# Will this change to a Trainium2 kernel pass its check?

The kernel runs 3 model parts in a row (dcn, ernie, nllbd) on the 8 cores of one Trainium2 chip. It is written with Tile and Bass and kept as a source tree under src/, which a build step joins into one file. The check builds it, runs it in the instruction-level simulator with the race detector on, and compares the outputs with a reference. The source before the change passes.

## The change

~~~diff
--- a/src/common/kit.py
+++ b/src/common/kit.py
@@ -17,7 +17,7 @@
         self.model.bank_of = self.arena.bank_of
         self.flags: set[str] = set()
         self.chain = None
-        self.left: dict[str, float] = {}
+        self.ranks: dict[str, int] = {}
         self.stream, self.pipeline = Stream(self, loads), Pipeline(self)
         self.sb, self.ring = self.arena.sb, self.arena.ring
         self.exchanges: dict[str, float] = {}
@@ -35,7 +35,7 @@
         self.log.append((stage, self.model.now))
         self.stream.pump()
     def stage(self, name: str, groups):
-        self.chain.left = self.left.get(name, self.chain.left)
+        self.chain.rank = self.ranks.get(name, self.chain.rank)
         self.enter(name)
         yield from groups
         self.flags.add(name)
--- a/src/common/weave.py
+++ b/src/common/weave.py
@@ -9,9 +9,8 @@
         except StopIteration as end:
             return end.value
 class Chain:
-    def __init__(self, name: str, groups):
-        self.name, self.groups, self.done, self.group = name, groups, False, None
-        self.left = 0.0
+    def __init__(self, name: str, groups, rank: int):
+        self.name, self.groups, self.rank, self.done, self.group = name, groups, rank, False, None
     def trace(self) -> None:
         self.group = next(self.groups, None)
         self.done = self.group is None
@@ -28,13 +27,13 @@
     for chain in chains:
         trace(chain)
     while any(not c.done for c in chains):
-        waiting = sorted(((c.start(model, kit.flags), -c.left, i) for i, c in enumerate(chains) if not c.done))
-        start, left, i = waiting[0]
+        waiting = sorted(((c.start(model, kit.flags), -c.rank, i) for i, c in enumerate(chains) if not c.done))
+        start, rank, i = waiting[0]
         chain = chains[i]
         assert start < float("inf"), [(c.name, c.group) for c in chains]
         engine, *rest = chain.group
         if engine != AFTER:
-            rivals = [w for w in waiting if w[1] < left and chains[w[2]].group[0] != AFTER]
+            rivals = [w for w in waiting if w[1] < rank and chains[w[2]].group[0] != AFTER]
             for other_start, _, j in sorted(rivals, key=lambda w: w[1]):
                 patience = min(PATIENCE, rest[0]) if chains[j].group[0] == engine else SAME
                 if other_start < start + patience:
--- a/src/plan.py
+++ b/src/plan.py
@@ -6,21 +6,21 @@
 from src.nllbd import plan as nllbd
 LONG = [
     ("dcn.in", 0, 8), ("dcn.c0", 8, 13), ("dcn.d1", 12, 22), ("dcn.d2", 21, 36), ("dcn.c1", 25, 36),
-    ("dcn.d3", 35, 40), ("dcn.c2", 39, 52), ("ernie.norm", 51, 63), ("nllbd.mem", 60, 66), ("ernie.qkv.a", 63, 75),
-    ("ernie.attn.a", 72, 79), ("ernie.o.a", 76, 82), ("ernie.x1.a", 79, 94), ("ernie.up.a", 91, 117),
-    ("ernie.down.a", 114, 123), ("ernie.out.a", 120, 131), ("nllbd.in", 128, 150), ("nllbd.qkv", 147, 152),
-    ("nllbd.attn", 149, 156), ("nllbd.o", 153, 179), ("nllbd.cq", 176, 187), ("nllbd.cattn", 184, 192),
-    ("nllbd.co", 189, 202), ("nllbd.up", 199, 208), ("nllbd.down", 205, 211), ("nllbd.out", 208, 214),
-    ("end", 214, 214),
+    ("dcn.d3", 35, 40), ("dcn.c2", 39, 52), ("ernie.norm", 51, 63), ("nllbd.mem", 60, 66), ("ernie.qkv.a", 63, 79),
+    ("ernie.attn.a", 76, 87), ("ernie.o.a", 84, 92), ("ernie.x1.a", 89, 101), ("ernie.up.a", 98, 125),
+    ("ernie.down.a", 122, 131), ("ernie.out.a", 128, 138), ("nllbd.in", 135, 155), ("nllbd.qkv", 152, 157),
+    ("nllbd.attn", 154, 160), ("nllbd.o", 157, 169), ("nllbd.cq", 166, 174), ("nllbd.cattn", 171, 179),
+    ("nllbd.co", 176, 189), ("nllbd.up", 186, 194), ("nllbd.down", 191, 199), ("nllbd.out", 196, 217),
+    ("end", 204, 217),
 ]
 HEAVY = [
-    ("ernie.attn.e", 74, 88), ("ernie.attn.b", 85, 104), ("ernie.attn.c", 101, 123), ("ernie.x1.b", 120, 146),
-    ("ernie.x1.c", 143, 175), ("ernie.out.b", 172, 197), ("ernie.out.c", 194, 217), ("end.fill", 214, 214),
+    ("ernie.attn.e", 69, 84), ("ernie.attn.b", 81, 116), ("ernie.attn.c", 113, 131), ("ernie.x1.b", 128, 140),
+    ("ernie.x1.c", 137, 183), ("ernie.out.b", 180, 207), ("ernie.out.c", 204, 207), ("end.fill", 204, 217),
 ]
 LIGHT = [
-    ("nllbd.ckv", 83, 84), ("ernie.qkv.e", 63, 77), ("ernie.qkv.b", 74, 97), ("ernie.qkv.c", 94, 104),
-    ("ernie.o.b", 101, 119), ("ernie.o.c", 116, 146), ("ernie.up.b", 143, 169), ("ernie.down.b", 166, 175),
-    ("ernie.up.c", 172, 185), ("ernie.down.c", 182, 214),
+    ("nllbd.ckv", 81, 82), ("ernie.qkv.e", 63, 72), ("ernie.qkv.b", 69, 92), ("ernie.qkv.c", 89, 116),
+    ("ernie.o.b", 113, 131), ("ernie.o.c", 128, 140), ("ernie.up.b", 137, 174), ("ernie.down.b", 171, 183),
+    ("ernie.up.c", 180, 203), ("ernie.down.c", 200, 217),
 ]
 STAGES = [Stage(*s, chain) for chain, stages in enumerate((LONG, HEAVY, LIGHT)) for s in stages]
 FIRST, LAST = "dcn.in", "end"
--- a/src/schedule.py
+++ b/src/schedule.py
@@ -21,13 +21,10 @@
     "ernie.hT.all.a": 8.5, "ernie.osum.in.a": 6.0, "ernie.h2T.all.a": 6.0, "ernie.part.in.a": 5.0,
     "nllbd.in": 5.0, "nllbd.mix.own": 4.5, "nllbd.mix.cross": 4.5, "nllbd.part.in": 4.0,
 }
-LEFT = {
-    "ernie.norm": 200, "nllbd.mem": 90, "ernie.qkv.a": 100, "ernie.attn.a": 99, "ernie.o.a": 98, "ernie.x1.a": 78, "ernie.up.a": 70,
-    "ernie.out.a": 60, "nllbd.in": 56, "nllbd.qkv": 48, "nllbd.attn": 46, "nllbd.o": 38, "nllbd.cq": 33, "nllbd.cattn": 30,
-    "nllbd.co": 22, "nllbd.up": 18, "nllbd.down": 14, "nllbd.out": 7,
-    "ernie.attn.e": 95, "ernie.attn.b": 94, "ernie.attn.c": 85, "ernie.x1.b": 75, "ernie.x1.c": 60, "ernie.out.b": 20, "ernie.out.c": 14,
-    "nllbd.ckv": 40, "ernie.qkv.e": 96, "ernie.qkv.b": 97, "ernie.qkv.c": 90, "ernie.o.b": 84, "ernie.o.c": 72, "ernie.up.b": 54,
-    "ernie.down.b": 44, "ernie.up.c": 38, "ernie.down.c": 30,
+RANKS = {
+    **{f"ernie.{name}": 8 for name in ("attn.e", "attn.b", "attn.c", "x1.b", "x1.c", "out.b", "out.c")},
+    **{f"ernie.{name}": 6 for name in ("qkv.e", "qkv.b", "qkv.c", "o.b", "o.c")},
+    **{name: 3 for name in ("nllbd.ckv", "ernie.up.b", "ernie.down.b", "ernie.up.c", "ernie.down.c")},
 }
 def run(tc, ins, outs) -> None:
     with tc.sbuf_pool(name="sbuf", bufs=1) as sbuf, tc.psum_pool(name="psum", bufs=1) as psum, tc.manual_schedule():
@@ -38,13 +35,11 @@
         with exchange.opened(kit, landings) as kit.net:
             dcn(kit)
             kit.exchanges, kit.outputs = EXCHANGES, make_outputs(kit)
-            kit.left = LEFT
-            weave(kit, [Chain("long", long_chain(kit)), Chain("heavy", heavy_chain(kit)), Chain("light", light_chain(kit))])
+            kit.ranks = RANKS
+            weave(kit, [Chain("long", long_chain(kit), 5), Chain("heavy", heavy_chain(kit), 8), Chain("light", light_chain(kit), 6)])
             kit.enter("end.fill")
-            kit.outputs["out1.c"].send()
-            kit.outputs["out1.c"].own()
+            kit.outputs["out1.c"].finish(fence=True)
             nllbd_leave.finish(kit)
-            kit.outputs["out1.c"].finish(fence=True)
         kit.enter("end")
         print("LOG", kit.model.free[PE], [(n, round(t, 1)) for n, t in kit.log])
 def make_outputs(kit) -> dict:
@@ -136,6 +131,7 @@
 def heavy_chain(kit):
     low, stage, landed = kit.ring(0, 3), kit.stage, kit.net.landed
     rings = kit.ring(0, 2), kit.ring(2, 1), kit.ring(2, 1)
+    yield AFTER, "ernie.qkv.a"
     yield AFTER, "ernie.qkv.e"
     yield from stage("ernie.attn.e", attention.attend(kit, "e", (1,), *rings))
     yield AFTER, "ernie.qkv.b"
@@ -155,6 +151,9 @@
     for name in ("out1.e", "out1.b"):
         kit.outputs[name].finish()
     yield from stage("ernie.out.c", ernie_leave.run(kit, low, C))
+    yield POOL, 0.1
+    kit.outputs["out1.c"].send()
+    kit.outputs["out1.c"].own()
 def light_chain(kit):
     ring, stage, landed = kit.ring(3, 3), kit.stage, kit.net.landed
     yield AFTER, "nllbd.mem"
~~~

## Review

The diff adds a wait of the heavy chain on flag ernie.qkv.a, moves the out1.c send into the heavy chain and replaces priorities by ranks. What do the chains in src/schedule.py build, and in which order do they take rings, flags and tiles?

~~~text
$ cat -n src/schedule.py | sed -n '28,107p'
28	    "ernie.attn.e": 95, "ernie.attn.b": 94, "ernie.attn.c": 85, "ernie.x1.b": 75, "ernie.x1.c": 60, "ernie.out.b": 20, "ernie.out.c": 14,
29	    "nllbd.ckv": 40, "ernie.qkv.e": 96, "ernie.qkv.b": 97, "ernie.qkv.c": 90, "ernie.o.b": 84, "ernie.o.c": 72, "ernie.up.b": 54,
30	    "ernie.down.b": 44, "ernie.up.c": 38, "ernie.down.c": 30,
31	}
32	def run(tc, ins, outs) -> None:
33	    with tc.sbuf_pool(name="sbuf", bufs=1) as sbuf, tc.psum_pool(name="psum", bufs=1) as psum, tc.manual_schedule():
34	        kit = Kit(tc, ins, outs, sbuf, psum, plan.STAGES, plan.slots(), plan.loads())
35	        kit.vec = Vectors(kit, plan.GROUPS)
36	        landings = {name: kit.sb(name)[:] for name in plan.LANDINGS}
37	        landings |= {name: outputs.landing(kit, name, *sizes) for name, sizes in OUTPUTS.items()}
38	        with exchange.opened(kit, landings) as kit.net:
39	            dcn(kit)
40	            kit.exchanges, kit.outputs = EXCHANGES, make_outputs(kit)
41	            kit.left = LEFT
42	            weave(kit, [Chain("long", long_chain(kit)), Chain("heavy", heavy_chain(kit)), Chain("light", light_chain(kit))])
43	            kit.enter("end.fill")
44	            kit.outputs["out1.c"].send()
45	            kit.outputs["out1.c"].own()
46	            nllbd_leave.finish(kit)
47	            kit.outputs["out1.c"].finish(fence=True)
48	        kit.enter("end")
49	        print("LOG", kit.model.free[PE], [(n, round(t, 1)) for n, t in kit.log])
50	def make_outputs(kit) -> dict:
51	    y0, ya, yb, yc = (kit.sb(name) for name in ("dcn.y", "ernie.y.a", "ernie.y.b", "ernie.y.c"))
52	    half, out = SHARE // 2, lambda name, *args, **more: outputs.Output(kit, name, *args, **more)
53	    every = [
54	        out("out0", y0[:], 0, 0, blocks=4, pieces=4),
55	        out("out1.a", ya[:], 1, 0, part=(1, 2)),
56	        out("out1.e", yb[:half, :], 1, 0, part=(0, 2)),
57	        out("out1.b", yb[half:, :], 1, 1),
58	        out("out1.c", yc[:], 1, 2),
59	    ]
60	    return {o.name: o for o in every}
61	def dcn(kit) -> None:
62	    consts.make(kit)
63	    dcn_enter.load(kit)
64	    kit.enter("dcn.in")
65	    warm(kit, 38)
66	    turns = kit.ring(2, 4)
67	    dcn_enter.turned(kit, turns, 0)
68	    kit.enter("dcn.c0")
69	    tiles = cross.start(kit, kit.ring(0, 2))
70	    dcn_enter.turned(kit, turns, 1)
71	    dcn_enter.own_channels(kit)
72	    kit.vec.turn("dcn.cols", kit.ring(6, 1))
73	    cross.run(kit, 0, tiles)
74	    kit.enter("dcn.d1")
75	    deep.first(kit, kit.ring(2, 4))
76	    kit.enter("dcn.d2")
77	    sums = deep.start_second(kit, kit.ring(2, 2))
78	    kit.enter("dcn.c1")
79	    cross.run(kit, 1, pairs.banks(kit.ring(0, 2), 4))
80	    deep.second(kit, sums)
81	    kit.enter("dcn.d3")
82	    sums = deep.last(kit, kit.ring(4, 4))
83	    kit.enter("dcn.c2")
84	    tail.cross(kit, kit.ring(0, 4))
85	    tail.norm(kit)
86	    rope.double(kit)
87	    warm(kit, 22)
88	    kit.vec.turn("ernie.cols", kit.ring(3, 1))
89	    kit.model.reset()
90	    tail.finish(kit, sums)
91	def long_chain(kit):
92	    high, stage, landed = kit.ring(6, 2), kit.stage, kit.net.landed
93	    y0, y1a = kit.outputs["out0"], kit.outputs["out1.a"]
94	    kit.hooks = {
95	        "ernie.osum.in.a": [lambda: ernie_enter.gather(kit, 2)],
96	        "ernie.h2T.all.a": [lambda: y0.send(1)],
97	        "nllbd.in": [lambda: y0.send(1)],
98	        "nllbd.mix.own": [lambda: y0.send(2), lambda: y1a.send(1)],
99	    }
100	    yield from stage("ernie.norm", ernie_enter.run(kit, kit.ring(0, 4)))
101	    yield from rope.tables(kit, kit.ring(2, 2))
102	    yield PE, 0.2
103	    kit.vec.turn("nllbd.turned", kit.ring(7, 1))
104	    yield from stage("nllbd.mem", memory.turned(kit, kit.ring(0, 2)))
105	    yield from stage("ernie.qkv.a", qkv.run(kit, high, QUERIES["a"]))
106	    yield from stage("ernie.attn.a", attention.attend(kit, "a", (0,), high, high, high))
107	    yield from stage("ernie.o.a", oproj.run(kit, high, A))
~~~

The heavy chain hunks start near line 136 of src/schedule.py in the diff. Which stages do the heavy and light chains run, on which rings, and after which flags?

~~~text
$ cat -n src/schedule.py | sed -n '108,187p'
108	    yield from stage("ernie.x1.a", oproj.norm(kit, high, A))
109	    yield PE, 0.2
110	    kit.vec.turn("nllbd.norms", high)
111	    yield from stage("ernie.up.a", mlp.up(kit, high, A))
112	    yield from stage("ernie.down.a", mlp.down(kit, high, A))
113	    y0.own()
114	    yield from stage("ernie.out.a", ernie_leave.run(kit, high, A))
115	    yield from stage("nllbd.in", nllbd_enter.send(kit))
116	    yield from nllbd_enter.begin(kit)
117	    yield from narrow.norm(kit, high, kit.sb("nllbd.in"), "a", parts=2)
118	    yield from stage("nllbd.qkv", narrow.qkv(kit, high))
119	    yield from stage("nllbd.attn", attend.own(kit, high))
120	    banks = yield from residual.begin(kit, high, "o")
121	    yield from stage("nllbd.o", residual.run(kit, banks, "o", kit.sb("nllbd.in")))
122	    yield from stage("nllbd.cq", narrow.norm(kit, high, kit.sb("nllbd.x"), "c"))
123	    yield from narrow.cross_q(kit, high)
124	    yield AFTER, "nllbd.ckv"
125	    yield from stage("nllbd.cattn", attend.cross(kit, high))
126	    banks = yield from residual.begin(kit, high, "co")
127	    yield from stage("nllbd.co", residual.run(kit, banks, "co", kit.sb("nllbd.x")))
128	    yield from stage("nllbd.up", narrow.norm(kit, high, kit.sb("nllbd.x"), "m"))
129	    yield from nllbd_mlp.up(kit, high)
130	    yield from stage("nllbd.down", nllbd_mlp.down(kit, high))
131	    y0.finish()
132	    y1a.own()
133	    y1a.finish()
134	    ps = yield from nllbd_leave.begin(kit, high)
135	    yield from stage("nllbd.out", nllbd_leave.run(kit, ps))
136	def heavy_chain(kit):
137	    low, stage, landed = kit.ring(0, 3), kit.stage, kit.net.landed
138	    rings = kit.ring(0, 2), kit.ring(2, 1), kit.ring(2, 1)
139	    yield AFTER, "ernie.qkv.e"
140	    yield from stage("ernie.attn.e", attention.attend(kit, "e", (1,), *rings))
141	    yield AFTER, "ernie.qkv.b"
142	    yield from stage("ernie.attn.b", attention.attend(kit, "b", (2, 3), *rings))
143	    yield AFTER, "ernie.qkv.c"
144	    yield from stage("ernie.attn.c", attention.attend(kit, "c", (4, 5), *rings))
145	    for c in (B, C):
146	        yield from landed(f"ernie.osum.in.{c.name}")
147	        yield from stage(f"ernie.x1.{c.name}", oproj.norm(kit, low, c))
148	    yield from landed("ernie.part.in.b")
149	    yield from stage("ernie.out.b", ernie_leave.run(kit, low, B))
150	    for name in ("out1.e", "out1.b"):
151	        yield POOL, 0.1
152	        kit.outputs[name].send()
153	        kit.outputs[name].own()
154	    yield from landed("ernie.part.in.c")
155	    for name in ("out1.e", "out1.b"):
156	        kit.outputs[name].finish()
157	    yield from stage("ernie.out.c", ernie_leave.run(kit, low, C))
158	def light_chain(kit):
159	    ring, stage, landed = kit.ring(3, 3), kit.stage, kit.net.landed
160	    yield AFTER, "nllbd.mem"
161	    yield from stage("ernie.qkv.e", qkv.run(kit, ring, QUERIES["e"]))
162	    for name in "bc":
163	        yield from landed(f"ernie.hT.all.{name}")
164	        yield from stage(f"ernie.qkv.{name}", qkv.run(kit, ring, QUERIES[name]))
165	        if name == "b":
166	            yield from stage("nllbd.ckv", memory.products(kit, ring))
167	    for c in (B, C):
168	        yield AFTER, f"ernie.attn.{c.name}"
169	        yield from stage(f"ernie.o.{c.name}", oproj.run(kit, ring, c))
170	    for c in (B, C):
171	        yield from landed(f"ernie.h2T.all.{c.name}")
172	        yield from stage(f"ernie.up.{c.name}", mlp.up(kit, ring, c))
173	        yield from stage(f"ernie.down.{c.name}", mlp.down(kit, ring, c))
~~~

From the diff's file src/common/weave.py: how is the next group chosen?

~~~text
$ cat -n src/common/weave.py | sed -n '1,60p'
1	from src.common.model import is_ap
2	AFTER = "after"
3	PATIENCE = 0.3
4	SAME = 0.12
5	def straight(groups):
6	    while True:
7	        try:
8	            next(groups)
9	        except StopIteration as end:
10	            return end.value
11	class Chain:
12	    def __init__(self, name: str, groups):
13	        self.name, self.groups, self.done, self.group = name, groups, False, None
14	        self.left = 0.0
15	    def trace(self) -> None:
16	        self.group = next(self.groups, None)
17	        self.done = self.group is None
18	    def start(self, model, flags: set) -> float:
19	        engine, *rest = self.group
20	        if engine == AFTER:
21	            return 0.0 if rest[0] in flags else float("inf")
22	        return max([model.free[engine]] + [model.when_written(x) if is_ap(x) else x.when_free(model) for x in rest[1:]])
23	def weave(kit, chains: list[Chain]) -> None:
24	    model = kit.model
25	    def trace(chain: Chain) -> None:
26	        kit.chain = chain
27	        chain.trace()
28	    for chain in chains:
29	        trace(chain)
30	    while any(not c.done for c in chains):
31	        waiting = sorted(((c.start(model, kit.flags), -c.left, i) for i, c in enumerate(chains) if not c.done))
32	        start, left, i = waiting[0]
33	        chain = chains[i]
34	        assert start < float("inf"), [(c.name, c.group) for c in chains]
35	        engine, *rest = chain.group
36	        if engine != AFTER:
37	            rivals = [w for w in waiting if w[1] < left and chains[w[2]].group[0] != AFTER]
38	            for other_start, _, j in sorted(rivals, key=lambda w: w[1]):
39	                patience = min(PATIENCE, rest[0]) if chains[j].group[0] == engine else SAME
40	                if other_start < start + patience:
41	                    start, chain = other_start, chains[j]
42	                    break
43	            model.now = start
44	        trace(chain)
~~~

The plan in src/plan.py was changed in the diff and feeds Kit through plan.STAGES, plan.slots and plan.loads at line 34 of src/schedule.py. Which stage spans does it hold?

~~~text
$ cat -n src/plan.py | sed -n '1,80p'
1	from dataclasses import replace
2	from src.common import consts
3	from src.common.arena import Stage
4	from src.dcn import plan as dcn
5	from src.ernie import plan as ernie
6	from src.nllbd import plan as nllbd
7	LONG = [
8	    ("dcn.in", 0, 8), ("dcn.c0", 8, 13), ("dcn.d1", 12, 22), ("dcn.d2", 21, 36), ("dcn.c1", 25, 36),
9	    ("dcn.d3", 35, 40), ("dcn.c2", 39, 52), ("ernie.norm", 51, 63), ("nllbd.mem", 60, 66), ("ernie.qkv.a", 63, 75),
10	    ("ernie.attn.a", 72, 79), ("ernie.o.a", 76, 82), ("ernie.x1.a", 79, 94), ("ernie.up.a", 91, 117),
11	    ("ernie.down.a", 114, 123), ("ernie.out.a", 120, 131), ("nllbd.in", 128, 150), ("nllbd.qkv", 147, 152),
12	    ("nllbd.attn", 149, 156), ("nllbd.o", 153, 179), ("nllbd.cq", 176, 187), ("nllbd.cattn", 184, 192),
13	    ("nllbd.co", 189, 202), ("nllbd.up", 199, 208), ("nllbd.down", 205, 211), ("nllbd.out", 208, 214),
14	    ("end", 214, 214),
15	]
16	HEAVY = [
17	    ("ernie.attn.e", 74, 88), ("ernie.attn.b", 85, 104), ("ernie.attn.c", 101, 123), ("ernie.x1.b", 120, 146),
18	    ("ernie.x1.c", 143, 175), ("ernie.out.b", 172, 197), ("ernie.out.c", 194, 217), ("end.fill", 214, 214),
19	]
20	LIGHT = [
21	    ("nllbd.ckv", 83, 84), ("ernie.qkv.e", 63, 77), ("ernie.qkv.b", 74, 97), ("ernie.qkv.c", 94, 104),
22	    ("ernie.o.b", 101, 119), ("ernie.o.c", 116, 146), ("ernie.up.b", 143, 169), ("ernie.down.b", 166, 175),
23	    ("ernie.up.c", 172, 185), ("ernie.down.c", 182, 214),
24	]
25	STAGES = [Stage(*s, chain) for chain, stages in enumerate((LONG, HEAVY, LIGHT)) for s in stages]
26	FIRST, LAST = "dcn.in", "end"
27	GROUPS = [*dcn.GROUPS, *ernie.GROUPS, *nllbd.GROUPS]
28	LANDING = "dcn.in"
29	LANDINGS = [s.name for s in (*dcn.landings(LANDING), *ernie.landings(LANDING), *nllbd.landings(LANDING))]
30	def slots():
31	    shared = [*consts.slots(FIRST, LAST, "ernie.qkv.c", "ernie.norm"), *(slot for group in GROUPS for slot in group.slots())]
32	    return shared + dcn.slots() + dcn.landings(LANDING) + ernie.slots() + ernie.landings(LANDING) + nllbd.slots() + nllbd.landings(LANDING)
33	def loads():
34	    d, e, n = dcn.loads(), ernie.loads(), nllbd.loads()
35	    held = lambda event, *groups: [replace(load, after=event) for group in groups for load in group]
36	    return [
37	        *d["c0"], *d["cols"],
38	        *held("dcn.x", d["d1"][:1]), *d["d1"][1:], *d["d2"][:1], *d["c1"], *d["d2"][1:], *d["d3"], *d["rows"][:1], *d["c2"], *d["rows"][1:],
39	        *e["cols"], *e["rope"], *n["vectors"][:1], *n["vectors"][2:], *e["heads"], *n["memory"],
40	        *held("ernie.hT.all.a", e["out"], n["vectors"][1:2], e["up"], e["down"]),
41	        *held("ernie.osum.in.a", n["narrow"][:2]),
42	        *held("ernie.h2T.all.a", n["narrow"][2:], n["own"]),
43	        *held("nllbd.in", n["cross"]),
44	        *held("nllbd.mix.own", n["mlp"]),
45	    ]
~~~

The plan and the stages name ernie stages a, e, b and c. Which lines in src/ name ernie.qkv, ernie.attn or ernie.out stages, so that spans of tiles tied to them can be followed?

~~~text
$ grep -rnE 'ernie\.(qkv|attn|out)|"end|end\.fill|nllbd\.out"' src
src/ernie/plan.py:27:    first_mix = {"a": "ernie.attn.a", "b": "ernie.attn.e", "c": "ernie.attn.c"}[c.name]
src/ernie/plan.py:42:        Slot(at("y"), (c.share, D), BF16, at("out"), "end" if c is A else "end.fill"),
src/ernie/plan.py:45:    out = [Slot(f"ernie.hT.all.{name}", (P, CORES, KD, SHARE), BF16, born, f"ernie.qkv.{last}") for name, last in zip("abc", "ebc")]
src/ernie/plan.py:55:    qkv, attn = "ernie.qkv.c", "ernie.attn.c"
src/ernie/plan.py:59:        *(Slot(f"ernie.hT.{name}", (P, KD, SHARE), BF16, "ernie.norm", "ernie.attn.a") for name in "abc"[:PARTS]),
src/ernie/plan.py:76:        Slot("ernie.qT", (P, HEADS, TOKENS), BF16, "ernie.qkv.a", attn),
src/ernie/plan.py:77:        Slot("ernie.kT", (P, TOKENS), BF16, "ernie.qkv.a", attn),
src/ernie/plan.py:78:        Slot("ernie.v", (P, BLOCKS, P), BF16, "ernie.qkv.a", attn),
src/nllbd/plan.py:8:    Group("nllbd.norms", {**{f"nllbd_{v}_{n}": D for n in "acm" for v in "gb"}, "nllbd_b_up": HIDDEN}, "ernie.qkv.a", "ernie.up.a", "nllbd.up"),
src/nllbd/plan.py:23:        Slot("nllbd.x", (TOKENS, D), F32, "nllbd.o", "nllbd.out"),
src/nllbd/plan.py:37:        Slot("nllbd.part", (TOKENS, D), BF16, "nllbd.down", "nllbd.out"),
src/nllbd/plan.py:38:        Slot("nllbd.last", (TOKENS, P), BF16, "nllbd.out", "end"),
src/nllbd/plan.py:45:        Slot("nllbd.part.in", (TOKENS, CORES, P), BF16, born, "nllbd.out"),
src/nllbd/plan.py:46:        Slot("nllbd.last.all", (TOKENS, CORES, P), BF16, born, "end"),
src/schedule.py:25:    "ernie.norm": 200, "nllbd.mem": 90, "ernie.qkv.a": 100, "ernie.attn.a": 99, "ernie.o.a": 98, "ernie.x1.a": 78, "ernie.up.a": 70,
src/schedule.py:26:    "ernie.out.a": 60, "nllbd.in": 56, "nllbd.qkv": 48, "nllbd.attn": 46, "nllbd.o": 38, "nllbd.cq": 33, "nllbd.cattn": 30,
src/schedule.py:27:    "nllbd.co": 22, "nllbd.up": 18, "nllbd.down": 14, "nllbd.out": 7,
src/schedule.py:28:    "ernie.attn.e": 95, "ernie.attn.b": 94, "ernie.attn.c": 85, "ernie.x1.b": 75, "ernie.x1.c": 60, "ernie.out.b": 20, "ernie.out.c": 14,
src/schedule.py:29:    "nllbd.ckv": 40, "ernie.qkv.e": 96, "ernie.qkv.b": 97, "ernie.qkv.c": 90, "ernie.o.b": 84, "ernie.o.c": 72, "ernie.up.b": 54,
src/schedule.py:43:            kit.enter("end.fill")
src/schedule.py:48:        kit.enter("end")
src/schedule.py:105:    yield from stage("ernie.qkv.a", qkv.run(kit, high, QUERIES["a"]))
src/schedule.py:106:    yield from stage("ernie.attn.a", attention.attend(kit, "a", (0,), high, high, high))
src/schedule.py:114:    yield from stage("ernie.out.a", ernie_leave.run(kit, high, A))
src/schedule.py:135:    yield from stage("nllbd.out", nllbd_leave.run(kit, ps))
src/schedule.py:139:    yield AFTER, "ernie.qkv.e"
src/schedule.py:140:    yield from stage("ernie.attn.e", attention.attend(kit, "e", (1,), *rings))
src/schedule.py:141:    yield AFTER, "ernie.qkv.b"
src/schedule.py:142:    yield from stage("ernie.attn.b", attention.attend(kit, "b", (2, 3), *rings))
src/schedule.py:143:    yield AFTER, "ernie.qkv.c"
src/schedule.py:144:    yield from stage("ernie.attn.c", attention.attend(kit, "c", (4, 5), *rings))
src/schedule.py:149:    yield from stage("ernie.out.b", ernie_leave.run(kit, low, B))
src/schedule.py:157:    yield from stage("ernie.out.c", ernie_leave.run(kit, low, C))
src/schedule.py:161:    yield from stage("ernie.qkv.e", qkv.run(kit, ring, QUERIES["e"]))
src/schedule.py:164:        yield from stage(f"ernie.qkv.{name}", qkv.run(kit, ring, QUERIES[name]))
src/schedule.py:168:        yield AFTER, f"ernie.attn.{c.name}"
src/dcn/plan.py:38:        Slot("dcn.y", (P, D), BF16, "dcn.c2", "end"),
src/plan.py:9:    ("dcn.d3", 35, 40), ("dcn.c2", 39, 52), ("ernie.norm", 51, 63), ("nllbd.mem", 60, 66), ("ernie.qkv.a", 63, 75),
src/plan.py:10:    ("ernie.attn.a", 72, 79), ("ernie.o.a", 76, 82), ("ernie.x1.a", 79, 94), ("ernie.up.a", 91, 117),
src/plan.py:11:    ("ernie.down.a", 114, 123), ("ernie.out.a", 120, 131), ("nllbd.in", 128, 150), ("nllbd.qkv", 147, 152),
(47 lines in all)
~~~

QUERIES at lines 105, 161 and 164 of src/schedule.py feeds qkv.run. Who writes the keys and values that attn.a and attn.e need, for parts a and e?

~~~text
$ cat -n src/ernie/qkv.py | sed -n '1,60p'
1	from src.common.dims import ACT, BF16, CORES, F32, KD, P, SHARE
2	from src.common.mm import busy, in_units, turn
3	from src.common.model import DVE, PE, SCALAR, Emptied
4	from src.ernie import rope
5	from src.ernie.config import HEADS, SCALE
6	def run(kit, ring, q):
7	    nc, wq, v, every = kit.nc, kit.sb("ernie.wq"), kit.sb("ernie.v"), kit.sb(f"ernie.hT.all.{'abc'[q.part]}")
8	    qT, kT, wide = kit.sb("ernie.qT"), kit.sb("ernie.kT"), SHARE * CORES
9	    all_cols = slice(q.part * wide, (q.part + 1) * wide)
10	    def of_keys(k: int):
11	        tokens = every[:, :, k, :]
12	        return tokens.rearrange("p r (e u) -> p e r u", e=2) if q.part == 0 else tokens
13	    def project(weight, rhs, n: int):
14	        ps = ring.next((P, n), F32)
15	        yield from in_units(nc, ps, ps[:], [(weight[:, k, :], rhs(k)) for k in range(KD)], n)
16	        return ps
17	    of_queries = lambda k: every[:, :, k, q.start : q.start + q.share]
18	    heads = [(wq[:, :, m * P : (m + 1) * P], of_queries, q.cols, qT[:, m, q.cols], SCALE) for m in range(HEADS)]
19	    keys = [(kit.sb("ernie.wk")[:], of_keys, all_cols, kT[:, all_cols], 1.0)]
20	    finish = None
21	    for i, (weight, rhs, cols, out, scale) in enumerate(keys * q.keys + heads):
22	        n = cols.stop - cols.start
23	        ps = yield from project(weight, rhs, n)
24	        raw = kit.sb(f"ernie.raw.{q.name}", i)[:, :n]
25	        yield SCALAR, 0.35, ps[:]
26	        nc.scalar.activation(out=raw, in_=ps[:], func=ACT.Copy, scale=scale)
27	        if finish:
28	            yield from finish
29	        yield DVE, 0.4, raw
30	        finish = rope.turn_pairs(kit, ring, raw, out, cols, q.name, 2 * i)
31	    if q.keys:
32	        vT = kit.sb(f"ernie.vT.{q.name}")
33	        ps = yield from project(kit.sb("ernie.wv")[:], of_keys, wide)
34	        yield SCALAR, 0.38, ps[:]
35	        nc.scalar.copy(out=vT[:], in_=ps[:])
36	    yield from finish
37	    if q.keys:
38	        back = ring.next((P, 2, P), BF16)
39	        yield PE, busy(2, P), Emptied(back), vT[:]
40	        for j in range(2):
41	            turn(kit, back[:, j, :], vT[:, j * P : (j + 1) * P], P)
42	        yield DVE, 0.3, back[:]
43	        nc.vector.tensor_copy(out=v[:, 2 * q.part : 2 * q.part + 2, :], in_=back[:])
~~~

The schedule passes QUERIES, A, B and C. Where in src/ are they defined, and where do the flags, kit.left, the arena's bytes and the outputs' finish, send and own live?

~~~text
$ grep -rnE 'QUERIES|^[ABC], |class (Arena|Stage|Slot|Output|Queries|Kit|Group|Stream|Pipeline|Model|Net)|def (send|own|finish|landed|enter|place|fence|pump|ready|attend)\b|\.left\b|\.rank|flags' src
src/ernie/config.py:26:A, B, C = Chunk("a", 0, 16), Chunk("b", 16, 48), Chunk("c", 64, 32)
src/ernie/config.py:29:class Queries:
src/ernie/config.py:39:QUERIES = {q.name: q for q in (Queries("a", 0, 0, 16, True), Queries("e", 0, 16, 16, False), Queries("b", 1, 0, 32, True), Queries("c", 2, 0, 32, True))}
src/ernie/rope.py:32:    def finish():
src/ernie/plan.py:6:from src.ernie.config import A, BLOCKS, C, CHUNKS, HEADS, HIDDEN, MINE, PARTS, QUERIES, TOKENS
src/ernie/plan.py:56:    out = [slot for q in QUERIES.values() for slot in query_slots(q)] + [slot for c in CHUNKS for slot in chunk_slots(c)]
src/ernie/attention.py:16:def attend(kit, name: str, blocks, for_scores, for_turns, for_mix):
src/nllbd/leave.py:16:    own = kit.sb("nllbd.x")[:, bass.ds(kit.rank_dve * P, P)]
src/nllbd/leave.py:23:def finish(kit) -> None:
src/nllbd/enter.py:4:def send(kit):
src/nllbd/attend.py:35:def own(kit, ring):
src/schedule.py:14:from src.ernie.config import A, B, C, QUERIES
src/schedule.py:41:            kit.left = LEFT
src/schedule.py:105:    yield from stage("ernie.qkv.a", qkv.run(kit, high, QUERIES["a"]))
src/schedule.py:161:    yield from stage("ernie.qkv.e", qkv.run(kit, ring, QUERIES["e"]))
src/schedule.py:164:        yield from stage(f"ernie.qkv.{name}", qkv.run(kit, ring, QUERIES[name]))
src/dcn/tail.py:35:def finish(kit, sums) -> None:
src/dcn/enter.py:7:    nc, pid, pid_act = kit.nc, kit.rank, kit.nc.scalar.partition_id()
src/common/model.py:21:class Model:
src/common/kit.py:8:class Kit:
src/common/kit.py:18:        self.flags: set[str] = set()
src/common/kit.py:20:        self.left: dict[str, float] = {}
src/common/kit.py:26:        self.rank = self.tc.nc.sync.partition_id()
src/common/kit.py:27:        self.parity = self.rank % 2
src/common/kit.py:28:        self.rank_dve = self.tc.nc.vector.partition_id()
src/common/kit.py:29:        self.parity_dve = self.rank_dve % 2
src/common/kit.py:32:    def enter(self, stage: str) -> None:
src/common/kit.py:38:        self.chain.left = self.left.get(name, self.chain.left)
src/common/kit.py:41:        self.flags.add(name)
src/common/outputs.py:6:class Output:
src/common/outputs.py:13:    def send(self, count: int = 99) -> None:
src/common/outputs.py:20:    def own(self) -> None:
src/common/outputs.py:22:    def finish(self, fence: bool = False) -> None:
src/common/arena.py:6:class Stage:
src/common/arena.py:12:class Slot:
src/common/arena.py:28:def place(slots: list[Slot], stages: list[Stage], margins=MARGINS[-1]) -> tuple[dict[str, int], int]:
src/common/arena.py:70:class Arena:
src/common/stream.py:11:class Stream:
src/common/stream.py:16:    def pump(self) -> None:
src/common/weave.py:14:        self.left = 0.0
(49 lines in all)
~~~

qkv.py lines 19 and 21 with config.py line 39 show that part a alone of the pair a and e writes the keys, so attn.e depends on ernie.qkv.a. grep pointed to arena.py for placement: do the stage spans of the plan decide which slots share bytes?

~~~text
$ cat -n src/common/arena.py | sed -n '1,80p'
1	from dataclasses import dataclass
2	from src.common.dims import BANK, BANKS, P, size_of
3	ALIGN = 32
4	MARGINS = ((16.0, 20.0), (12.0, 15.0), (8.0, 15.0), (5.0, 12.0), (1.0, 10.0))
5	@dataclass(frozen=True)
6	class Stage:
7	    name: str
8	    start: float
9	    end: float
10	    chain: int = 0
11	@dataclass(frozen=True)
12	class Slot:
13	    name: str
14	    shape: tuple
15	    dtype: object
16	    born: str
17	    dies: str
18	    copies: int = 1
19	    @property
20	    def stride(self) -> int:
21	        n = size_of(self.dtype)
22	        for d in self.shape[1:]:
23	            n *= d
24	        return -(-n // ALIGN) * ALIGN
25	    @property
26	    def nbytes(self) -> int:
27	        return self.stride * self.copies
28	def place(slots: list[Slot], stages: list[Stage], margins=MARGINS[-1]) -> tuple[dict[str, int], int]:
29	    near, far = margins
30	    at = {s.name: (i, s) for i, s in enumerate(stages)}
31	    life = {}
32	    for s in slots:
33	        (a, born), (b, dies) = at[s.born], at[s.dies]
34	        assert s.name not in life and born.start <= dies.end, s.name
35	        life[s.name] = (a, born, b, dies)
36	    def before(x, y) -> bool:
37	        (_, _, end, dies), (start, born, _, _) = x, y
38	        if dies.chain == born.chain:
39	            return end < start and dies.end + near <= born.start
40	        return dies.end + far <= born.start
41	    def apart(x, y) -> bool:
42	        return before(x, y) or before(y, x)
43	    done: list[tuple[int, int, tuple]] = []
44	    offsets = {}
45	    for slot in sorted(slots, key=lambda s: (-s.nbytes, life[s.name][0], life[s.name][2])):
46	        mine = life[slot.name]
47	        busy = sorted((lo, hi) for lo, hi, other in done if not apart(mine, other))
48	        start = 0
49	        for lo, hi in busy:
50	            if start + slot.nbytes <= lo:
51	                break
52	            start = max(start, hi)
53	        offsets[slot.name] = start
54	        done.append((start, start + slot.nbytes, mine))
55	    return offsets, max(hi for _, hi, _ in done)
56	class Ring:
57	    def __init__(self, arena: "Arena", first: int, count: int, more: tuple = ()):
58	        assert first + count <= BANKS
59	        self.arena, self.banks, self.count, self.turn = arena, [*range(first, first + count), *more], count + len(more), 0
60	    def next(self, shape, dtype, name: str = "ps"):
61	        nbytes = size_of(dtype)
62	        for d in shape[1:]:
63	            nbytes *= d
64	        wide = -(-nbytes // BANK)
65	        if self.turn % self.count + wide > self.count:
66	            self.turn = 0
67	        bank = self.banks[self.turn % self.count]
68	        self.turn = (self.turn + wide) % self.count
69	        return self.arena.bank(bank, shape, dtype, name)
70	class Arena:
71	    def __init__(self, sbuf, psum, slots: list[Slot], stages: list[Stage], limit: int):
72	        self.sbuf, self.psum = sbuf, psum
73	        self.slots = {s.name: s for s in slots}
74	        for margins in MARGINS:
75	            self.offsets, self.total = place(slots, stages, margins)
76	            if self.total <= limit:
77	                break
78	        assert self.total <= limit, f"the plan takes {self.total} bytes of a partition, {limit} are there"
79	        self.tiles: dict[tuple[str, int], object] = {}
80	        self.bank_of: dict[str, int] = {}
~~~

The heavy chain now calls send and own of out1.c before the final fence. In src/common/outputs.py, which queues and order do send, own and finish use?

~~~text
$ cat -n src/common/outputs.py | sed -n '1,60p'
1	from concourse import mybir
2	from src.common.dims import BF16, CORES, D, SHARE, WIDE_BLOCK
3	SP = mybir.EngineType.SP
4	def landing(kit, name: str, blocks: int, rows: int):
5	    return kit.nc.dram_tensor(name.replace(".", "_"), [blocks, CORES, rows, D], BF16)[:, :, :, :]
6	class Output:
7	    def __init__(self, kit, name: str, rows, index: int, first: int, blocks: int = 1, part: tuple = (0, 1), pieces: int = 1):
8	        self.kit, self.name, self.rows, self.blocks, self.pieces, self.sent = kit, name, rows, blocks, pieces, 0
9	        start, step = part
10	        self.count = SHARE // step
11	        whole = kit.outs[index][first * WIDE_BLOCK : (first + blocks) * WIDE_BLOCK, :]
12	        self.out = whole.rearrange("(s r q e) d -> s r q e d", s=blocks, r=CORES, e=step)[:, :, :, start, :]
13	    def send(self, count: int = 99) -> None:
14	        land, n = self.kit.net.landings[self.name], self.count // self.pieces
15	        for i in range(self.sent, min(self.sent + count, self.pieces)):
16	            q = slice(i * n, (i + 1) * n)
17	            rows = self.rows[q.start * self.blocks : q.stop * self.blocks, :]
18	            self.kit.net.to_first(self.name, lambda rank: land[:, rank, q, :].rearrange("s q d -> q s d"), rows)
19	            self.sent = i + 1
20	    def own(self) -> None:
21	        self.kit.nc.sync.dma_start(out=self.out[:, 0].rearrange("s q d -> q s d"), in_=self.rows)
22	    def finish(self, fence: bool = False) -> None:
23	        kit, land = self.kit, self.kit.net.landings[self.name]
24	        self.send()
25	        kit.net.end_first(self.name, self.pieces)
26	        if fence:
27	            kit.nc.gpsimd.memset(kit.sb("fence")[:], 0.0)
28	        for arm in kit.tc.SwitchCoreId([SP]):
29	            if arm.logical % CORES == 0:
30	                for s in range(self.blocks):
31	                    kit.nc.sync.dma_start(out=self.out[s, 1:], in_=land[s, 1:])
~~~

outputs.py lines 18 to 27 send by net.to_first, end by net.end_first and then, with fence set, write a fence tile on gpsimd; arena.py lines 39 to 40 share bytes by planned times. How do these net routines and the fence wait, and which semaphores do they count?

~~~text
$ grep -rnE 'def |sem|wait|fence|then_|critical|prepare|trigger' src/common/exchange.py
11:def address(arm, rank: int):
14:def target(arm, rank: int) -> dict:
17:def incoming(arm, rank: int) -> int:
20:    def __init__(self, kit, cc, landings: dict):
22:        self.sem = dict(zip(landings, cc.sems, strict=True))
24:    def _touch(self, name: str):
28:        return self.kit.nc.gpsimd.tensor_copy(out=self.kit.sb("fence")[:1, :1], in_=some[:1, :1])
29:    def _broadcast(self, name: str, src, **form) -> None:
30:        model, out, sem = self.kit.model, self.landings[name], self.sem[name]
31:        inc = self.cc.remote_dma_broadcast_einops(out, src, remote_sem=sem, **form)
32:        self.cc.wait_inc(sem, inc, acquire=[out])
47:    def gather(self, name: str, src, pattern: str, sizes=None) -> None:
49:    def scatter(self, name: str, src, pattern: str, sizes=None) -> None:
51:    def landed(self, name: str):
54:    def swap_pairs(self, name: str, pieces: list) -> None:
55:        out, sem = self.landings[name], self.sem[name]
58:                self.cc.remote_dma(piece(out), src, remote_sem=sem, **target(arm, arm.logical % CORES ^ 1))
59:        self.cc.wait_inc(sem, ALL_ENGINES * len(pieces), acquire=[out])
60:    def to_first(self, name: str, piece, src) -> None:
61:        sem = self.sem[name]
65:                self.cc.remote_dma(piece(rank), src, remote_sem=sem, **target(arm, 0))
67:    def end_first(self, name: str, pieces: int) -> None:
68:        out, sem = self.landings[name], self.sem[name]
71:                self.cc.wait_inc(sem, pieces * sum(incoming(arm, r) for r in range(1, CORES)), acquire=[out])
73:def opened(kit, landings: dict):
74:    with kit.tc.collective(replica_groups=GROUPS, shared_outs=list(landings.values()), sems=len(landings)) as cc:
~~~

outputs.py alone does not show what the fence orders. The diff puts finish of out1.c ahead of nllbd_leave.finish. In src/nllbd/leave.py, which exchange does that finish wait for, and does it need a fence after or before itself?

~~~text
$ cat -n src/nllbd/leave.py | sed -n '1,50p'
1	from concourse import bass, mybir
2	from src.common.dims import ALU, CORES, F32, P
3	from src.common.mm import accumulate, busy, in_units
4	from src.common.model import DVE, PE, POOL, Emptied
5	from src.nllbd.config import TOKENS
6	SP = mybir.EngineType.SP
7	def begin(kit, ring):
8	    ps = ring.next((TOKENS, P), F32)
9	    yield PE, busy(1, P), Emptied(ps)
10	    accumulate(kit.nc, ps[:], [(kit.sb("ones")[:1, :TOKENS], kit.vec.row("nllbd_b_down", 0, P))], last=False)
11	    return ps
12	def run(kit, ps):
13	    nc, part, last = kit.nc, kit.sb("nllbd.part.in"), kit.sb("nllbd.last")
14	    eye = kit.sb("ident")[:TOKENS, :TOKENS]
15	    yield from in_units(nc, None, ps[:], [(eye, part[:, r, :]) for r in range(CORES)], P, first=False)
16	    own = kit.sb("nllbd.x")[:, bass.ds(kit.rank_dve * P, P)]
17	    yield DVE, 0.3, ps[:]
18	    nc.vector.tensor_tensor(out=last[:], in0=ps[:], in1=own, op=ALU.add)
19	    yield POOL, 0.1, last[:]
20	    land = kit.net.landings["nllbd.last.all"]
21	    kit.net.to_first("nllbd.last.all", lambda rank: land[:, rank, :], last[:])
22	    nc.sync.dma_start(out=kit.outs[2][:, :P], in_=last[:])
23	def finish(kit) -> None:
24	    kit.net.end_first("nllbd.last.all", 1)
25	    kit.nc.gpsimd.memset(kit.sb("fence")[:], 0.0)
26	    for arm in kit.tc.SwitchCoreId([SP]):
27	        if arm.logical % CORES == 0:
28	            kit.nc.sync.dma_start(out=kit.outs[2][:, P:], in_=kit.sb("nllbd.last.all")[:, 1:, :])
~~~

leave.py lines 24 to 28 wait for nllbd.last.all alone and write their own fence; exchange.py line 22 gives each landing its own semaphore, so finish order is free of shared counts. Which Ernie slots have lives tied to the new spans of src/plan.py?

~~~text
$ cat -n src/ernie/plan.py | sed -n '8,84p'
8	KH = HIDDEN // P
9	WIDE = SHARE * CORES
10	def query_slots(q) -> list[Slot]:
11	    at = lambda name: f"ernie.{name}.{q.name}"
12	    n = WIDE if q.keys else CORES * q.share
13	    return [
14	        Slot(at("raw"), (P, n), BF16, at("qkv"), at("qkv"), copies=3),
15	        Slot(at("rope"), (P, n), BF16, at("qkv"), at("qkv"), copies=4),
16	        *([Slot(at("vT"), (P, n), BF16, at("qkv"), at("qkv"))] if q.keys else []),
17	    ]
18	def attention_slots(name: str, keys: int) -> list[Slot]:
19	    at = lambda part: f"ernie.{part}.{name}"
20	    return [
21	        Slot(at("p"), (P, 1, keys * P), BF16, at("attn"), at("attn"), copies=3),
22	        Slot(at("pT"), (P, keys, HEADS, P), BF16, at("attn"), at("attn"), copies=2),
23	        Slot(at("sm"), (P, 3, 1), F32, at("attn"), at("attn"), copies=4),
24	    ]
25	def chunk_slots(c) -> list[Slot]:
26	    at = lambda name: f"ernie.{name}.{c.name}"
27	    first_mix = {"a": "ernie.attn.a", "b": "ernie.attn.e", "c": "ernie.attn.c"}[c.name]
28	    return [
29	        Slot(at("mix"), (P, HEADS, CORES, c.share), BF16, first_mix, at("o")),
30	        Slot(at("osum"), (P, CORES, KD, c.share), BF16, at("o"), at("x1")),
31	        Slot(at("x1T"), (P, KD, c.share), F32, at("x1"), at("out")),
32	        Slot(at("x1g"), (P, KD, c.share), F32, at("x1"), at("x1")),
33	        Slot(at("sq"), (P, KD, c.share), BF16, at("x1"), at("x1")),
34	        Slot(at("ms"), (c.share, 1), F32, at("x1"), at("x1")),
35	        Slot(at("diag"), (c.share, c.share), F32, at("x1"), at("x1")),
36	        Slot(at("h2T"), (P, KD, c.share), BF16, at("x1"), at("up")),
37	        Slot(at("th"), (P, c.tokens), F32, at("up"), at("up"), copies=2),
38	        Slot(at("act"), (P, c.tokens), F32, at("up"), at("up"), copies=2),
39	        Slot(at("hidT"), (P, KH, c.tokens), BF16, at("up"), at("down")),
40	        Slot(at("part"), (P, CORES, KD, c.share), BF16, at("down"), at("out")),
41	        Slot(at("yT"), (P, KD, c.share), BF16, at("out"), at("out")),
42	        Slot(at("y"), (c.share, D), BF16, at("out"), "end" if c is A else "end.fill"),
43	    ]
44	def landings(born: str) -> list[Slot]:
45	    out = [Slot(f"ernie.hT.all.{name}", (P, CORES, KD, SHARE), BF16, born, f"ernie.qkv.{last}") for name, last in zip("abc", "ebc")]
46	    for c in CHUNKS:
47	        at = lambda name: f"ernie.{name}.{c.name}"
48	        out += [
49	            Slot(at("osum.in"), (P, CORES, KD, c.share), BF16, born, at("x1")),
50	            Slot(at("h2T.all"), (P, CORES, KD, c.share), BF16, born, at("up")),
51	            Slot(at("part.in"), (P, CORES, KD, c.share), BF16, born, at("out")),
52	        ]
53	    return out
54	def slots() -> list[Slot]:
55	    qkv, attn = "ernie.qkv.c", "ernie.attn.c"
56	    out = [slot for q in QUERIES.values() for slot in query_slots(q)] + [slot for c in CHUNKS for slot in chunk_slots(c)]
57	    out += [slot for name, keys in (("a", 2), ("e", 2), ("b", 4), ("c", BLOCKS)) for slot in attention_slots(name, keys)]
58	    return out + [
59	        *(Slot(f"ernie.hT.{name}", (P, KD, SHARE), BF16, "ernie.norm", "ernie.attn.a") for name in "abc"[:PARTS]),
60	        Slot("ernie.wq", (P, KD, HEADS * P), BF16, "dcn.in", qkv),
61	        Slot("ernie.wk", (P, KD, P), BF16, "dcn.in", qkv),
62	        Slot("ernie.wv", (P, KD, P), BF16, "dcn.in", qkv),
63	        Slot("ernie.wo", (P, HEADS, D), BF16, "dcn.c2", f"ernie.o.{C.name}"),
64	        Slot("ernie.wg", (P, KD, HIDDEN), BF16, "ernie.norm", f"ernie.up.{C.name}"),
65	        Slot("ernie.wu", (P, KD, HIDDEN), BF16, "ernie.norm", f"ernie.up.{C.name}"),
66	        Slot("ernie.wd", (P, KH, D), BF16, "dcn.c2", f"ernie.down.{C.name}"),
67	        Slot("ernie.cs", (P, 2, BLOCKS, 64), BF16, "dcn.in", "ernie.norm"),
68	        Slot("ernie.cs2", (P, 2, BLOCKS, 64, 2), BF16, "dcn.c2", "ernie.norm"),
69	        Slot("ernie.cosT", (P, TOKENS), BF16, "ernie.norm", qkv),
70	        Slot("ernie.sinT", (P, TOKENS), BF16, "ernie.norm", qkv),
71	        Slot("ernie.y0T", (P, KD, MINE), BF16, "ernie.norm", f"ernie.x1.{C.name}"),
72	        Slot("ernie.y0g", (P, KD, MINE), F32, "ernie.norm", "ernie.norm"),
73	        Slot("ernie.junk", (P, HALF), BF16, "dcn.c2", "dcn.c2", copies=2),
74	        Slot("ernie.ss", (P, 2), F32, "dcn.c2", "ernie.norm"),
75	        Slot("ernie.diag", (P, MINE), F32, "ernie.norm", "ernie.norm"),
76	        Slot("ernie.qT", (P, HEADS, TOKENS), BF16, "ernie.qkv.a", attn),
77	        Slot("ernie.kT", (P, TOKENS), BF16, "ernie.qkv.a", attn),
78	        Slot("ernie.v", (P, BLOCKS, P), BF16, "ernie.qkv.a", attn),
79	    ]
80	def loads():
81	    heads = [blocks("ernie.wk", "ernie_w_k", KD, 0, P), blocks("ernie.wq", "ernie_w_q", KD, 0, HEADS * P), blocks("ernie.wv", "ernie_w_v", KD, 0, P)]
82	    return {
83	        "cols": [g.load() for g in GROUPS],
84	        "rope": [rope.load()],
~~~

src/ernie/plan.py lines 18 to 42 and 76 to 78 showed lives tied to stage names, mix.b from ernie.attn.e, and keys from ernie.qkv.a to ernie.attn.c; no slot life is edited by the diff. They did not show the addresses, since the shape constants and margin chosen were not read; byte reuse across chains stays open. Does the changed kernel build, run without a race and match the reference?

## Verdict

1. The change swaps the time-left priorities for ranks, retimes the plan, adds AFTER ernie.qkv.a to the heavy chain, sends out1.c there and finishes it before nllbd.last.all.
2. Keys and values: config.py line 39 gives e no keys; qkv.py lines 19, 21 and 30 (keys) and 31 to 43 (values) let a write them for both. Before, the heavy chain waited for ernie.qkv.e alone, so priorities 100 and 96 helped order attn.e. Ranks 5 and 6 could let light finish first; the added AFTER closes this, since schedule.py line 105 must end before attn.e is traced.
3. Flags: ernie.qkv.a lies on the long chain ahead of its AFTER nllbd.ckv at line 124, so the new AFTER adds no cycle among the chains.
4. Banks: heavy uses 0 to 2 and light 3 to 5 (lines 137, 159); the long chain's ring at line 92 takes 6 and 7. Use of 0 to 3 by norm, tables and mem precedes qkv.a on the long chain, and light starts after nllbd.mem.
5. Outputs: exchange.py line 22 has a semaphore per landing; end_first waits for its own. Both sends are traced inside weave, before either finish; each finish writes the fence itself (outputs.py line 27, leave.py line 25).
6. Open: arena.py lines 36 to 40 share bytes across chains by planned times. Addresses and real times were not read; the spans likely follow the new order. This weighs most; passes is likely.

Forecast: passes.

## The check

~~~text
tile_stack_dcn_ernie_nllbd.py: 43 modules, 1936 lines
Relative error of output 0 in the simulator: 3.301e-03
Relative error of output 1 in the simulator: 4.540e-03
Relative error of output 2 in the simulator: 5.549e-03
1 passed
~~~

## What the pass rests on

The check passed with 1 passed and output errors at most 5.549e-03. The candidate is the added wait on ernie.qkv.a. src/common/model.py gives when_written, used at weave.py line 22: what does it return for keys that no instruction has yet written?

~~~text
$ cat -n src/common/model.py | sed -n '15,94p'
15	    return n
16	class Emptied:
17	    def __init__(self, tile):
18	        self.tile = tile[:]
19	    def when_free(self, model) -> float:
20	        return model.when_read(self.tile)
21	class Model:
22	    def __init__(self):
23	        self.bank_of: dict[str, int] = {}
24	        self.reset()
25	    def reset(self) -> None:
26	        self.free = dict.fromkeys(ENGINES, 0.0)
27	        self.written: dict[str, list] = {}
28	        self.read: dict[str, list] = {}
29	        self.matmuls = [(-WINDOW, 0.0, 2 * BAR)]
30	        self.now = 0.0
31	    def _where(self, ap) -> tuple[str, int, int]:
32	        name, size, (pitch, _), *dims = ap.tensor.name, size_of(ap.dtype), *ap.ap
33	        if isinstance(ap.offset, int):
34	            lo = ap.offset % pitch if pitch else ap.offset
35	            hi = lo + sum(step * (count - 1) for step, count in dims) + 1
36	        else:
37	            lo, hi = 0, pitch
38	        if name in self.bank_of:
39	            base = self.bank_of[name] * BANK
40	            return "psum", base + lo * size, base + hi * size
41	        return name, lo * size, hi * size
42	    @staticmethod
43	    def _last(table: dict, place, engine: str = "") -> float:
44	        key, lo, hi = place
45	        times = [t + (SYNC if who != engine else 0.0) for a, b, t, who in table.get(key, ()) if a < hi and lo < b]
46	        return max(times, default=0.0)
47	    def when_written(self, ap) -> float:
48	        return self._last(self.written, self._where(ap))
49	    def when_read(self, ap) -> float:
50	        return self._last(self.read, self._where(ap))
51	    def put(self, table: dict, place, time: float, engine: str) -> None:
52	        key, lo, hi = place
53	        rest = [x for x in table.get(key, ()) if not (lo <= x[0] and x[1] <= hi and x[2] <= time)]
54	        table[key] = [*rest, (lo, hi, time, engine)]
55	    def arrives(self, ap, time: float) -> None:
56	        self.put(self.written, self._where(ap), time, "")
57	    def run(self, engine: str, took: float, outs: list, ins: list, columns_: tuple = ()) -> None:
58	        ins, outs = [self._where(x) for x in ins], [self._where(x) for x in outs]
59	        start = self.free[engine]
60	        for place in ins:
61	            start = max(start, self._last(self.written, place, engine))
62	        for place in outs:
63	            start = max(start, self._last(self.written, place, engine), self._last(self.read, place, engine))
64	        if engine == PE:
65	            took = self._matmul(start, took, *columns_)
66	        end = self.free[engine] = start + took
67	        for place in ins:
68	            self.put(self.read, place, end, engine)
69	        for place in outs:
70	            self.put(self.written, place, end, engine)
71	    def work(self, until: float) -> float:
72	        since = until - WINDOW
73	        return sum(n * (min(end, until) - max(start, since)) / (end - start) for start, end, n in self.matmuls if end > since)
74	    def _matmul(self, start: float, passes: float, n: int, rows: int) -> float:
75	        self.matmuls = [m for m in self.matmuls if m[1] > start - WINDOW]
76	        took = passes * max(LEAST, n * (FAST if self.work(start) >= BAR else SLOW))
77	        self.matmuls.append((start, start + took, n * rows / 128))
78	        return took
79	def took(engine: str, name: str, kwargs: dict, out) -> float:
80	    source = next((kwargs[k] for k in ("in_", "in0") if is_ap(kwargs.get(k))), out)
81	    sources = [kwargs[k] for k in ("in_", "in0", "in1") if is_ap(kwargs.get(k))]
82	    n = columns(source) if name in ("tensor_reduce", "bn_stats") else columns(out)
83	    if engine == POOL:
84	        return 0.6 if kwargs.get("op") == "pow" or name == "tensor_tensor" else 0.12
85	    psum = any("PSUM" in str(s.space).upper() for s in sources)
86	    narrow = all(size_of(s.dtype) == 2 for s in sources)
87	    if engine == SCALAR:
88	        extra = 0.09 * is_ap(kwargs.get("bias")) + 0.1 * is_ap(kwargs.get("scale")) + 0.09 * is_ap(kwargs.get("accum_out"))
89	        return (0.06 if narrow and psum else 0.17) + n / 1200 + extra
90	    if name in ("reciprocal", "bn_aggr"):
91	        return 0.16 if name == "reciprocal" else 0.27
92	    if name in ("tensor_copy", "tensor_scalar"):
93	        if psum:
94	            return 0.14 + n / (1920 if narrow else 960)
~~~

The grep over src/ placed attend at src/ernie/attention.py line 16. Which reads of ernie.kT and ernie.v does attend make for part e, and do any of its groups wait in the model for those tensors?

~~~text
$ cat -n src/ernie/attention.py | sed -n '1,75p'
1	from src.common.dims import BF16, F32, HALF, P, spans
2	from src.common.mm import busy, turn
3	from src.common.model import DVE, PE, SCALAR, Emptied
4	from src.common.softmax import divide, peak, powers
5	from src.ernie.config import HEADS, home, keys_of
6	ONE = slice(0, 1)
7	def scores(kit, ps, head: int, block: int) -> None:
8	    nc, width, masks, kT = kit.nc, keys_of(block) * P, kit.sb("masks"), kit.sb("ernie.kT")
9	    q = kit.sb("ernie.qT")[:, head, block * P : (block + 1) * P]
10	    mask = (masks[:, 0::2, :], masks[:, 1:3, :])[block] if block < 2 else masks[:, 0, :]
11	    masked = slice(width - (2 * P if block < 2 else P), width)
12	    nc.tensor.matmul(ps[:, masked], lhsT=kit.sb("ident")[:], rhs=mask, start=True, stop=False)
13	    nc.tensor.matmul(ps[:, masked], lhsT=q, rhs=kT[:, masked], start=False, stop=True)
14	    for a, n in spans(masked.start, HALF):
15	        nc.tensor.matmul(ps[:, a : a + n], lhsT=q, rhs=kT[:, a : a + n], start=True, stop=True)
16	def attend(kit, name: str, blocks, for_scores, for_turns, for_mix):
17	    nc, v = kit.nc, kit.sb("ernie.v")
18	    tile = lambda part, i: kit.sb(f"ernie.{part}.{name}", i)
19	    def begin(i: int, block: int, head: int):
20	        width = keys_of(block) * P
21	        ps = for_scores.next((P, 1, width), F32)
22	        yield PE, busy(1, width + P), Emptied(ps), kit.sb("ernie.qT")[:, head, block * P : (block + 1) * P], kit.sb("ernie.kT")[:, :width]
23	        scores(kit, ps[:, 0, :], head, block)
24	        probs, stats = tile("p", i)[:, :, :width], tile("sm", i)
25	        yield DVE, 0.07 + width / 960, ps[:]
26	        peak(kit, ps, stats, ONE)
27	        yield SCALAR, 0.3 + width / 1200, stats[:, 0, :]
28	        powers(kit, ps, probs, stats, 0)
29	        return i, block, head, probs
30	    def turned(i: int, block: int, head: int, probs):
31	        yield DVE, 0.5, tile("sm", i)[:, 1, :]
32	        divide(kit, probs, tile("sm", i), ONE)
33	        n = keys_of(block)
34	        back = for_turns.next((P, n, P), BF16)
35	        yield PE, busy(n, P), Emptied(back), probs
36	        for k in range(n):
37	            turn(kit, back[:, k, :], probs[:, 0, k * P : (k + 1) * P], P)
38	        on_dve = head == 1 and block < 2
39	        yield (DVE if on_dve else SCALAR), 0.1 + n * P / 1200, back[:]
40	        copy = nc.vector.tensor_copy if on_dve else nc.scalar.copy
41	        copy(out=tile("pT", block)[:, :n, head, :], in_=back[:])
42	    def mixed(block: int):
43	        pT, n = tile("pT", block), keys_of(block)
44	        chunk, cores, cols = home(block)
45	        ps = for_mix.next((P, HEADS, P), F32)
46	        yield PE, busy(n, 2 * P), Emptied(ps), pT[:, :n, :, :], v[:, :n, :]
47	        for k in range(n):
48	            nc.tensor.matmul(ps[:], lhsT=v[:, k, :], rhs=pT[:, k, :, :], start=k == 0, stop=k == n - 1)
49	        yield DVE, 0.42, ps[:]
50	        out = kit.sb(f"ernie.mix.{chunk.name}")[:, :, cores, cols]
51	        nc.vector.tensor_copy(out=out, in_=ps[:].rearrange("p h (s q) -> p h s q", s=cores.stop - cores.start))
52	    before, to_mix = None, None
53	    units = [(block, head) for block in blocks for head in range(HEADS)]
54	    for i, unit in enumerate([*units, None]):
55	        this = (yield from begin(i, *unit)) if unit else None
56	        if before:
57	            yield from turned(*before)
58	        if to_mix is not None:
59	            yield from mixed(to_mix)
60	        to_mix = before[1] if before and before[2] == HEADS - 1 else None
61	        before = this
62	    yield from mixed(to_mix)
~~~

Without the added wait, the timing of stages a and e decides whether attn.e is traced ahead of the keys. The kernel prints a LOG line of stages and model times at the end of run: when do ernie.qkv.a, ernie.qkv.e and ernie.attn.e begin in check.log?

~~~text
$ grep -rnE 'LOG|passed' check.log
(not printed)
~~~

model.py line 46 returns 0.0 for unwritten memory; attention.py lines 22 and 46 name kT and v in model waits, and for part e lines 13 and 48 read them; the LOG enters ernie.qkv.b at 16.9, after qkv.e, yet attn.a and attn.e at 20.8, after qkv.a. So the added wait likely held attn.e back. Does attn.e run ahead of keys or values once that wait alone is gone?

The line yield AFTER, "ernie.qkv.a" in heavy_chain keeps attn.e from being traced before qkv.a has traced its writes of ernie.kT and ernie.v for part 0. Part e writes only queries, and the light chain at rank 6 overtakes the long one at rank 5. Without the line, ernie.qkv.e alone releases attn.e, and the model counts unwritten memory as ready at 0.0. A read of kT or v traced ahead of its write has no producer to wait for and finds bytes that are unwritten or another tensor's.

~~~diff
--- a/src/schedule.py
+++ b/src/schedule.py
@@ -131,7 +131,6 @@
 def heavy_chain(kit):
     low, stage, landed = kit.ring(0, 3), kit.stage, kit.net.landed
     rings = kit.ring(0, 2), kit.ring(2, 1), kit.ring(2, 1)
-    yield AFTER, "ernie.qkv.a"
     yield AFTER, "ernie.qkv.e"
     yield from stage("ernie.attn.e", attention.attend(kit, "e", (1,), *rings))
     yield AFTER, "ernie.qkv.b"
~~~

Bad read: the build likely succeeds, then the simulator stops at a matmul of attention.py, line 13 on ernie.kT or line 48 on ernie.v, with a message of uninitialized or potentially conflicting bytes.

~~~text
tile_stack_dcn_ernie_nllbd.py: 43 modules, 1935 lines
E   concourse.bass_interp.WorkerFailure: Worker process crashed during simulation: 1 (exit code 1), 2 (exit code 1), 3 (exit code 1), 4 (exit code 1), 5 (exit code 1), 6 (exit code 1), 7 (exit code 1), 8 (exit code 1)
E   Worker 1 raised RuntimeError: Attempt to read data for sbuf tensor ernie_kT_0_4054 (id: 103) accessed memory that's potentially conflicting with
E     - dcn_cols_0_367 (debug: Some(OpDebugInfo(OpDebugInfoData { op_name: None, tensorizer_id: None, filename: Some("tile_stack_dcn_ernie_nllbd.py"), lineno: Some(111), bass_funcname: Some("common_arena__Arena.sb"), kernel_name: Some("test_tile_stack_dcn_ernie_nllbd:timed_kernel"), 
E    [len(self.mem_ids) = 233]
E   caused by RuntimeError: in instruction I-4106: OpDebugInfo(OpDebugInfoData { op_name: None, tensorizer_id: None, filename: Some("tile_stack_dcn_ernie_nllbd.py"), lineno: Some(228), bass_funcname: Some("common_model__Engine.__getattr__.<locals>.timed"), kernel_name: Some("test_tile_stack_dcn_ernie_nllbd:timed_kernel"), 
E   (The other workers' errors are in this exception's `raised`, and on stderr.)
1 failed
~~~

## Why

In src/ernie/qkv.py, part a writes the columns of ernie.kT and the blocks of ernie.v that parts a and e share; part e has keys set to False in src/ernie/config.py. In the changed src/schedule.py, heavy_chain waits for the flag ernie.qkv.a before attn.e, so those writes are traced before its reads. With that line alone removed, a read of ernie_kT found bytes potentially conflicting with dcn_cols; the printed messages name no race. The runs isolate this wait, but not the ranks, the retimed spans or the moved out1.c output.

In these runs the kernel failed with attn.e released by ernie.qkv.e alone under the new ranks and spans, and passed with the added wait; the earlier source, with its own priorities and spans, passed without it.

Read before the verdict: src/schedule.py:28-107, src/schedule.py:108-187, src/common/weave.py:1-60, src/plan.py:1-80, src/ernie/qkv.py:1-60, src/common/arena.py:1-80, src/common/outputs.py:1-60, src/nllbd/leave.py:1-50, src/ernie/plan.py:8-84.
